# Will this change to a Trainium2 kernel pass its check?

The kernel runs 3 model parts in a row (lintf, moonenc, read2) on the 8 cores of one Trainium2 chip. It is written with Tile and Bass and kept as a source tree under src/, which a build step joins into one file. The check builds it, runs it in the instruction-level simulator with the race detector on, and compares the outputs with a reference. The source before the change passes.

## The change

~~~diff
--- a/src/common/arena.py
+++ b/src/common/arena.py
@@ -16,7 +16,7 @@
     "lintf.sums": (5, 6, 7, 5),
     "lintf.qkv": (2, 3), "lintf.heads": 5,
     "lintf.rows": 4,
-    "lintf.scores": 6, "lintf.state": 7,
+    "lintf.scores": (6, 2), "lintf.state": 7,
     "lintf.mix": (0, 1, 4),
     "lintf.project": (2, 3), "lintf.norm2": (0, 1),
     "lintf.up": (0, 1, 2, 3, 4, 5, 6, 7), "lintf.down": (0, 1, 2, 3),
--- a/src/lintf/attend.py
+++ b/src/lintf/attend.py
@@ -95,8 +95,8 @@
     scores.keep(k, t, 2)
     qkv.rows(k, t, 5)
     scores.keep(k, t, 3)
+    mix.divide(k, t, 0)
     scores.keep(k, t, 4)
-    mix.divide(k, t, 0)
     scores.keep(k, t, 5)
     mix.divide(k, t, 1)
     mix.divide(k, t, 2)
--- a/src/lintf/scores.py
+++ b/src/lintf/scores.py
@@ -1,18 +1,18 @@
 from src.common.arena import PSUM
 from src.common.core import Alu
-from src.lintf.config import HEAD
-BANK, STATE = PSUM["lintf.scores"], PSUM["lintf.state"]
+from src.lintf.config import HEAD, TILES
+BANKS, STATE = PSUM["lintf.scores"], PSUM["lintf.state"]
 PAIRS = 2
 def multiply(k, t, i):
     nc, odd = k.nc, i % 2
     nc.tensor.wait_ge(k.val_a, i + 1)
     if i == 0:
         nc.tensor.wait_ge(k.e0, 1)
-    nc.tensor.wait_ge(k.score_d, i)
+    nc.tensor.wait_ge(k.score_d, i if i < TILES - 1 else 0)
     for h in range(2):
         for n, j in enumerate(range(i - odd, i + 1)):
             at = 128 * ((1 + odd) * h + n)
-            put = nc.tensor.matmul(k.banks[BANK][:, at:at + 128], t.qkT[:, 2, 128 * j:128 * j + 128], t.qkT[:, h, 128 * i:128 * i + 128],
+            put = nc.tensor.matmul(k.banks[BANKS[i // (TILES - 1)]][:, at:at + 128], t.qkT[:, 2, 128 * j:128 * j + 128], t.qkT[:, h, 128 * i:128 * i + 128],
                                    start=True, stop=True)
     put.then_inc(k.score, 1)
     if i < 2 * PAIRS:
@@ -32,7 +32,7 @@
 def keep(k, t, i):
     width = 128 * (1 + i % 2)
     k.nc.vector.wait_ge(k.score, i + 1)
-    src = k.banks[BANK][:, :2 * width].rearrange("p (h t) -> p h t", h=2)
+    src = k.banks[BANKS[i // (TILES - 1)]][:, :2 * width].rearrange("p (h t) -> p h t", h=2)
     mask = k.const.mask[:, 256 - width:].unsqueeze(1).to_broadcast([128, 2, width])
     k.nc.vector.tensor_tensor(t.sT[:, i, :, :width], src, mask, op=Alu.mult).then_inc(k.score_d, 1)
 
--- a/src/schedule.py
+++ b/src/schedule.py
@@ -23,7 +23,7 @@
     fold.selectors(k, lt)
     own.prepare(k)
     out, up, down = lintf_plan.later_loads(lt, ins)
-    weights.run("load_lintf", [lintf_plan.own_loads(lt, ins, k.nc.sync.partition_id()), out, up, constants.late_loads(k.const, ins), moonenc_plan.angle_loads(mt, ins), moonenc_plan.qkvo_loads(mt, ins, 0)])
+    weights.run("load_lintf", [lintf_plan.own_loads(lt, ins, k.nc.sync.partition_id()), out, up, constants.late_loads(k.const, ins), moonenc_plan.angle_loads(mt, ins)])
     lintf.attend_and_share(k, lt)
     constants.turn_late(k)
     lintf.project_and_share(k, lt)
@@ -33,25 +33,25 @@
     (up0, dn0), (up1, dn1) = (moonenc_plan.mlp_loads(mt, ins, l) for l in range(2))
     weights.run("load_table0", [tables[:2]], pace=1)
     table.run(k, rt, 0)
-    weights.run("load_down", [down, tables[6:8], tables[10:11]], pace=2)
+    weights.run("load_down", [down, moonenc_plan.qkvo_loads(mt, ins, 0), tables[10:11]], pace=2)
     lintf.expand_and_share(k, lt, 8)
     lintf.finish(k, lt, 4, lintf.rest(k, lt, 0, 4, 0))
-    weights.run("load_moon0", [up0], pace=3)
+    weights.run("load_table3", [tables[6:8], tables[8:9]], pace=3)
     moonenc.enter_and_share(k, mt, 0, lt.y0[0], lintf.rest(k, lt, 0, 0, 4, mt.x))
     table.run(k, rt, 3)
-    weights.run("load_table4", [tables[8:10], dn0], pace=4)
+    weights.run("load_table4", [tables[9:10], up0], pace=4)
     moonenc.attend_and_share(k, mt, 0, 4)
     y0 = lintf.keep_rows(k, lt, 0)
     table.run(k, rt, 4)
     moonenc.finish(k, mt, 0, lintf.rest(k, lt, 4, 4, 0))
-    weights.run("load_moon1", [moonenc_plan.qkvo_loads(mt, ins, 1), tables[4:6], tables[11:], dn1], pace=5)
+    weights.run("load_moon1", [dn0, moonenc_plan.qkvo_loads(mt, ins, 1), tables[4:6], tables[11:]], pace=5)
     moonenc.enter_and_share(k, mt, 1, mt.x, lintf.rest(k, lt, 8, 4, 1))
     table.run(k, rt, 2)
     moonenc.attend_and_share(k, mt, 1, 4, lambda: lintf.share_rest(k, lt))
     weights.run("load_up1", [up1], pace=6)
     read2.clear(k, rt)
     table.run(k, rt, 5)
-    weights.run("load_table1", [read2_plan.mlp_loads(rt, ins), tables[2:3]], pace=7)
+    weights.run("load_table1", [dn1, read2_plan.mlp_loads(rt, ins), tables[2:3]], pace=7)
     moonenc.finish(k, mt, 1, read2.fold(k, rt, lintf.totals(k, lt)))
     y0 = lintf.keep_rows(k, lt, 1, y0)
     read2.enter_and_share(k, rt, mt)
~~~

## Review

The diff moves weight loads in src/schedule.py between runs, and gives the lintf scores a second PSUM bank. This read starts from the schedule hunk: in what order do the runs, loads and consumers stand in src/schedule.py before the change?

~~~text
$ cat -n src/schedule.py | sed -n '1,75p'
1	from src.common import constants, core, norms, own, stream
2	from src.lintf import fold
3	from src.lintf import layer as lintf
4	from src.lintf import plan as lintf_plan
5	from src.moonenc import layer as moonenc
6	from src.moonenc import plan as moonenc_plan
7	from src.read2 import layer as read2
8	from src.read2 import plan as read2_plan
9	from src.read2 import table
10	def run(tc, ins, outs):
11	    k = core.Core(tc)
12	    k.const, k.norm, k.own = constants.place(k), norms.place(k), own.place(k)
13	    lt, mt, rt = lintf_plan.place(k), moonenc_plan.place(k), read2_plan.place(k)
14	    with tc.manual_schedule():
15	        program(k, lt, mt, rt, ins, outs)
16	    k.close()
17	def program(k, lt, mt, rt, ins, outs):
18	    weights = stream.Stream(k)
19	    tables = read2_plan.table_loads(rt, ins)
20	    weights.run("load_first", lintf_plan.first_loads(lt, ins), queues=lintf_plan.FIRST_QUEUES)
21	    norms.prepare(k)
22	    constants.prepare(k)
23	    fold.selectors(k, lt)
24	    own.prepare(k)
25	    out, up, down = lintf_plan.later_loads(lt, ins)
26	    weights.run("load_lintf", [lintf_plan.own_loads(lt, ins, k.nc.sync.partition_id()), out, up, constants.late_loads(k.const, ins), moonenc_plan.angle_loads(mt, ins), moonenc_plan.qkvo_loads(mt, ins, 0)])
27	    lintf.attend_and_share(k, lt)
28	    constants.turn_late(k)
29	    lintf.project_and_share(k, lt)
30	    lintf.fold_up(k, lt)
31	    moonenc.heads(k, mt)
32	    moonenc.tables(k, mt)
33	    (up0, dn0), (up1, dn1) = (moonenc_plan.mlp_loads(mt, ins, l) for l in range(2))
34	    weights.run("load_table0", [tables[:2]], pace=1)
35	    table.run(k, rt, 0)
36	    weights.run("load_down", [down, tables[6:8], tables[10:11]], pace=2)
37	    lintf.expand_and_share(k, lt, 8)
38	    lintf.finish(k, lt, 4, lintf.rest(k, lt, 0, 4, 0))
39	    weights.run("load_moon0", [up0], pace=3)
40	    moonenc.enter_and_share(k, mt, 0, lt.y0[0], lintf.rest(k, lt, 0, 0, 4, mt.x))
41	    table.run(k, rt, 3)
42	    weights.run("load_table4", [tables[8:10], dn0], pace=4)
43	    moonenc.attend_and_share(k, mt, 0, 4)
44	    y0 = lintf.keep_rows(k, lt, 0)
45	    table.run(k, rt, 4)
46	    moonenc.finish(k, mt, 0, lintf.rest(k, lt, 4, 4, 0))
47	    weights.run("load_moon1", [moonenc_plan.qkvo_loads(mt, ins, 1), tables[4:6], tables[11:], dn1], pace=5)
48	    moonenc.enter_and_share(k, mt, 1, mt.x, lintf.rest(k, lt, 8, 4, 1))
49	    table.run(k, rt, 2)
50	    moonenc.attend_and_share(k, mt, 1, 4, lambda: lintf.share_rest(k, lt))
51	    weights.run("load_up1", [up1], pace=6)
52	    read2.clear(k, rt)
53	    table.run(k, rt, 5)
54	    weights.run("load_table1", [read2_plan.mlp_loads(rt, ins), tables[2:3]], pace=7)
55	    moonenc.finish(k, mt, 1, read2.fold(k, rt, lintf.totals(k, lt)))
56	    y0 = lintf.keep_rows(k, lt, 1, y0)
57	    read2.enter_and_share(k, rt, mt)
58	    read2.gate_and_share(k, rt, 6)
59	    weights.run("load_table1b", [tables[3:4]], pace=8)
60	    table.run(k, rt, 1, range(4))
61	    read2.sum_and_share(k, rt)
62	    table.run(k, rt, 1, range(4, 8))
63	    halves = [(y0[:, 512 * c:512 * c + 512], outs[0][:, 512 * c:512 * c + 512]) for c in range(2)]
64	    read2.read_and_share(k, rt, halves, (mt.y1[:], outs[1]), 8)
65	    read2.finish(k, rt, outs[2], 12)
~~~

The order is printed: lines 20 to 65 of src/schedule.py show each weights.run and the calls that follow it, with qkvo_loads 0, up0, dn0, dn1 and tables[6:9] being moved by the change. The class behind weights is stream.Stream, imported at line 1. How does it choose queues, pace loads and signal readers?

~~~text
$ cat -n src/common/stream.py | sed -n '1,80p'
1	from src.common.core import whole
2	RING = 11
3	class Stream:
4	    def __init__(self, k):
5	        self.k, self.next = k, 0
6	        self.ring = [k.tc.alloc_semaphore(f"load{r}") for r in range(RING)]
7	    def run(self, name, groups, pace=0, queues=()):
8	        k, done, turns = self.k, {}, list(queues)
9	        assert len(groups) <= RING, name
10	        with k.tc.tile_critical(name=name, done=done):
11	            if pace:
12	                k.nc.sync.wait_ge(k.pace, pace)
13	            for group in groups:
14	                sem = self.ring[self.next % RING]
15	                self.next += 1
16	                for _, dst, src in group:
17	                    queue = (k.nc.sync, k.nc.scalar)[turns.pop(0) if turns else 0]
18	                    queue.dma_start(out=dst, in_=src).then_inc(sem, 16)
19	                done[(sem, 16 * len(group))] = [tensor for tensor, _, _ in group]
20	            whole(done)
~~~

stream.py lines 2 to 19 show one ring semaphore of 11 per group, at 16 per transfer, with the pace wait on nc.sync, so the change shifts which groups share a semaphore and what queues behind each pace wait. The loads come from moonenc_plan in src/schedule.py lines 26, 33 and 47. Where are their targets placed?

~~~text
$ cat -n src/moonenc/plan.py | sed -n '1,75p'
1	from src.common.core import BF, F32
2	from src.moonenc.config import KP
3	def place(k):
4	    rows = [(f"w_{n}{l}", "moon", 3328 * j, (KP, 4, 416), BF) for j, n in enumerate("qkv") for l in range(2)]
5	    rows += [(f"w_o{l}", "moon", 9984, (52, 8, 416), BF) for l in range(2)]
6	    for l in range(2):
7	        at = 16640 + 24960 * l
8	        rows += [
9	            (f"w_up{l}", "moon", at, (KP + 1, 4, 1664), BF),
10	            (f"w_dn{l}", "moon", at + 13312, (128, 13, 416), BF),
11	            (f"b_dn{l}", "moon", at + 24128, (1, 416), BF),
12	        ]
13	    return k.arena.place_all("moon", rows + [
14	        ("pT", "live", 0, (128, 4608), BF),
15	        ("turn", "flip", 46400, (96, 4, 8, 16, 2), F32),
16	        ("out", "live", 4096, (52, 8, 3, 96), BF),
17	        ("vB", "flip", 46400, (52, 768), BF),
18	        ("gT", "live", 0, (128, 13, 96), BF),
19	        ("got", "live", 17952, (128, 8, 3, 96), BF),
20	        ("kB", "flip", 51200, (128, 768), BF),
21	        ("qB", "flip", 52736, (128, 768), BF),
22	        ("V", "flip", 54304, (128, 6, 53), BF),
23	        ("mix", "flip", 50496, (128, 6, 52), BF),
24	        ("mixT", "live", 9856, (52, 8, 96), BF),
25	        ("hd_k", "mail", 832, (96, 8, 52), BF),
26	        ("hd_q", "mail", 1664, (96, 8, 52), BF),
27	        ("mixA", "live", 11392, (52, 8, 96), BF),
28	        ("h", "live", 12928, (96, 416), BF),
29	        ("hT", "live", 24896, (128, 4, 96), BF),
30	        ("x", "live", 22848, (96, 416), F32),
31	        ("nm", "live", 24512, (128, 6), BF),
32	        ("inv", "live", 24544, (128, 6), F32),
33	        ("tab", "live", 24576, (96, 2, 16, 2), F32),
34	        ("raw", "live", 22848, (128, 6, 2, 16), BF),
35	        ("y1", "live", 12928, (96, 416), BF),
36	    ])
37	def weight(t, name, l):
38	    return getattr(t, f"{name}{l}")
39	def qkvo_loads(t, ins, l):
40	    out = []
41	    for n in "kqv":
42	        w = weight(t, f"w_{n}", l)
43	        out.append((w, w[:], ins[f"moonenc_w_{n}"][l].rearrange("(p k) n -> p k n", p=KP)))
44	    w = weight(t, "w_o", l)
45	    return out + [(w, w[:], ins["moonenc_w_o"][l].rearrange("(h e) n -> e h n", h=8))]
46	def mlp_loads(t, ins, l):
47	    up, dn, bd = (weight(t, n, l) for n in ("w_up", "w_dn", "b_dn"))
48	    src, parts = ins["moonenc_w_up"][l].rearrange("(p k) n -> p k n", p=KP), [slice(416 * c, 416 * c + 416) for c in range(4)]
49	    return [
50	        *((up, up[:KP, :, cols], src[:, :, cols]) for cols in parts),
51	        (up, up[KP:, 3, :], ins["moonenc_b_up"][l].rearrange("(o n) -> o n", o=1)),
52	    ], [
53	        (dn, dn[:], ins["moonenc_w_down"][l].rearrange("(k p) n -> p k n", p=128)),
54	        (bd, bd[:], ins["moonenc_b_down"][l].rearrange("(o n) -> o n", o=1)),
55	    ]
56	def angle_loads(t, ins):
57	    return [(t.raw, t.raw[:, :, j, :], ins[n].rearrange("(i p) n -> p i n", p=128)) for j, n in enumerate(("moonenc_cos", "moonenc_sin"))]
~~~

moonenc/plan.py lines 4 to 12 show q, k, v and o weights of both layers at the same moon offsets, and up0, dn0, up1, dn1 at fixed moon offsets from 16640; other owners of moon were not shown. place_all at line 13 is the arena's, which the diff names. How do regions and PSUM banks work in src/common/arena.py?

~~~text
$ cat -n src/common/arena.py | sed -n '1,80p'
1	from concourse import mybir
2	BF, F32 = mybir.dt.bfloat16, mybir.dt.float32
3	SIZE = {BF: 2, F32: 4}
4	REGIONS = {
5	    "const": (0, 6400),
6	    "mail": (6400, 3392),
7	    "moon": (9792, 66560),
8	    "table": (76352, 55296),
9	    "flip": (131648, 55296),
10	    "live": (186944, 25888),
11	}
12	TOTAL = 212832
13	BANKS, PAIRED = 8, 4
14	PSUM = {
15	    "lintf.flip": (0, 1),
16	    "lintf.sums": (5, 6, 7, 5),
17	    "lintf.qkv": (2, 3), "lintf.heads": 5,
18	    "lintf.rows": 4,
19	    "lintf.scores": 6, "lintf.state": 7,
20	    "lintf.mix": (0, 1, 4),
21	    "lintf.project": (2, 3), "lintf.norm2": (0, 1),
22	    "lintf.up": (0, 1, 2, 3, 4, 5, 6, 7), "lintf.down": (0, 1, 2, 3),
23	    "lintf.finish": (4, 5), "lintf.rest": (0, 1, 2), "lintf.totals": (0, 1),
24	    "moon.angles": 5, "moon.norm": (7, 5), "moon.k_q": (6, 4), "moon.v": (0, 5), "moon.heads": (1, 7),
25	    "moon.scores": (0, 1),
26	    "moon.rows": 4, "moon.by_token": 7, "moon.weights": (5, 6),
27	    "moon.mix": (7, 0, 4),
28	    "moon.project": (6, 4), "moon.up": (2, 3, 7), "moon.down": (6, 4),
29	    "read.enter": 0, "read.gate": 0, "read.hid": 2, "read.down": (7, 5), "read.sum": 5, "read.roots": 5,
30	    "read.logits": (0, 1, 2, 3), "read.flip": (4, 5), "read.out": (6, 7), "read.merge": (0, 4),
31	    "table": (0, 1, 2, 3),
32	    "idle": 3,
33	}
34	class Arena:
35	    def __init__(self, nc):
36	        self.nc, self.base, self.placed = nc, -(-nc.sbuf_base // 32) * 32, {}
37	        self.slab = nc.sbuf_tensor("slab", [128, TOTAL // 4], F32)
38	        self.slab.__enter__()
39	    def close(self):
40	        self.slab.__exit__(None, None, None)
41	    def place(self, name, region, at, shape, dtype):
42	        first, size = REGIONS[region]
43	        need = SIZE[dtype]
44	        for n in shape[1:]:
45	            need *= n
46	        assert at % 32 == 0 and at + need <= size, f"{name}: {at} + {need} bytes in {region} ({size})"
47	        assert name not in self.placed, name
48	        self.placed[name] = self.nc.alloc_sbuf_tensor_at(name, list(shape), dtype, offset=self.base + first + at)
49	        return self.placed[name]
50	    def place_all(self, prefix, rows):
51	        out = type(prefix, (), {})()
52	        for name, region, at, shape, dtype in rows:
53	            setattr(out, name, self.place(f"{prefix}_{name}", region, at, shape, dtype))
54	        return out
~~~

The places of the moonenc weights are known, but not who else lies on the same bytes; the region name moon and the table and mlp loads of src/schedule.py lines 19 and 54 lead to the other placements. Which rows of src/ are placed in moon, and which place the tables and the read2 mlp weights?

~~~text
$ grep -rnE '"moon"|"w_[a-z0-9_]*"|"tab|table_loads|def mlp_loads|def later_loads|def own_loads' src
src/schedule.py:19:    tables = read2_plan.table_loads(rt, ins)
src/common/arena.py:7:    "moon": (9792, 66560),
src/common/arena.py:8:    "table": (76352, 55296),
src/common/arena.py:31:    "table": (0, 1, 2, 3),
src/moonenc/tail.py:15:        done[(k.mm, 2)] = [weight(t, "w_o", l), t.mixA]
src/moonenc/tail.py:18:        done[(k.mm, 5)] = [weight(t, "w_up", l)]
src/moonenc/tail.py:21:        done[(k.mm, 7)] = [weight(t, "w_dn", l), weight(t, "b_dn", l), t.gT, c.ones]
src/moonenc/mlp.py:9:    w, (first, last) = weight(t, "w_up", l), GROUPS[g]
src/moonenc/mlp.py:29:    w = weight(t, "w_dn", l)
src/moonenc/plan.py:4:    rows = [(f"w_{n}{l}", "moon", 3328 * j, (KP, 4, 416), BF) for j, n in enumerate("qkv") for l in range(2)]
src/moonenc/plan.py:5:    rows += [(f"w_o{l}", "moon", 9984, (52, 8, 416), BF) for l in range(2)]
src/moonenc/plan.py:9:            (f"w_up{l}", "moon", at, (KP + 1, 4, 1664), BF),
src/moonenc/plan.py:10:            (f"w_dn{l}", "moon", at + 13312, (128, 13, 416), BF),
src/moonenc/plan.py:11:            (f"b_dn{l}", "moon", at + 24128, (1, 416), BF),
src/moonenc/plan.py:13:    return k.arena.place_all("moon", rows + [
src/moonenc/plan.py:33:        ("tab", "live", 24576, (96, 2, 16, 2), F32),
src/moonenc/plan.py:44:    w = weight(t, "w_o", l)
src/moonenc/plan.py:46:def mlp_loads(t, ins, l):
src/moonenc/plan.py:47:    up, dn, bd = (weight(t, n, l) for n in ("w_up", "w_dn", "b_dn"))
src/moonenc/enter.py:10:    w = weight(t, ("w_k", "w_q")[n], l)
src/moonenc/enter.py:14:    w = weight(t, "w_v", l)
src/moonenc/enter.py:75:        done[(k.mm, 2)] = [weight(t, "w_k", l), weight(t, "w_q", l)]
src/moonenc/enter.py:76:        done[(k.val, 2)] = [weight(t, "w_v", l)]
src/moonenc/outproj.py:9:    w = weight(t, "w_o", l)
src/read2/plan.py:5:        *((f"tab{q}", "table", 9216 * q, (128, 8, 576), BF) for q in range(PAIRS)),
src/read2/plan.py:8:        ("P", "moon", 0, (128, 3, 512), BF),
src/read2/plan.py:9:        ("PT", "moon", 3072, (128, 3, 4, 128), BF),
src/read2/plan.py:10:        ("acc", "moon", 6144, (128, 576), F32),
src/read2/plan.py:13:        ("diag", "moon", 9600, (128, 8, 128), BF),
src/read2/plan.py:14:        ("w_gu", "moon", 16640, (128, 5, 2, 192), BF),
src/read2/plan.py:15:        ("w_dn", "moon", 20480, (96, 2, 640), BF),
src/read2/plan.py:16:        ("x2", "moon", 23040, (16, 640), BF),
src/read2/plan.py:17:        ("sg", "moon", 24320, (128, 192), F32),
src/read2/plan.py:18:        ("hid", "moon", 25088, (128, 192), BF),
src/read2/plan.py:19:        ("hidT", "moon", 25472, (96, 2, 128), BF),
src/read2/plan.py:22:        ("root", "moon", 27424, (16, 1), F32), ("rK", "moon", 27456, (128, 1), F32),
src/read2/plan.py:23:        ("sq", "moon", 28704, (128, 5, 128), BF),
src/read2/plan.py:24:        ("xK", "moon", 29984, (128, 5, 128), BF),
src/read2/plan.py:26:        ("yA", "moon", 31264, (128, 8, 5, 16), BF),
src/read2/plan.py:29:        ("hf", "moon", 34304, (128, 6, 128), BF),
(79 lines in all)
~~~

Arena lines 34 to 54 place by fixed offset, and arena lines 17 and 21 show bank 2 in lintf.qkv and lintf.project, besides the changed lintf.scores; the moon grep pointed to tail.py line 21 for w_dn. The change puts the dn0 load at load_moon1, after moonenc.finish of layer 0. Does the tail that finish leads to read w_dn0, and with which waits?

~~~text
$ cat -n src/moonenc/tail.py | sed -n '1,60p'
1	from src.common import norms
2	from src.common.core import counts, touch, whole
3	from src.moonenc import mlp, outproj
4	from src.moonenc.plan import weight
5	def run(k, t, l, beside):
6	    done, c, b = {}, k.const, k.banks
7	    with k.tc.tile_critical(name=f"moon_tail{l}", done=done):
8	        touch(k.nc.vector, t.x, t.h, t.hT)
9	        touch(k.nc.scalar, t.hT, t.gT)
10	        touch(k.nc.gpsimd, k.norm.root)
11	        outproj.run(k, t, l)
12	        mlp.run(k, t, l, beside)
13	        norms.finish(k, done, 1, t.h)
14	        counts(done, (k.flip_a, 1))
15	        done[(k.mm, 2)] = [weight(t, "w_o", l), t.mixA]
16	        done[(k.flip, 2)] = [c.ident]
17	        done[(k.flip_d, 1)] = [b[5], c.late_f]
18	        done[(k.mm, 5)] = [weight(t, "w_up", l)]
19	        done[(k.mm_a, 2)] = [b[2]]
20	        done[(k.mm_a, 3)] = [t.hT, b[7]]
21	        done[(k.mm, 7)] = [weight(t, "w_dn", l), weight(t, "b_dn", l), t.gT, c.ones]
22	        done[(k.mm_d, 4 - 2 * l)] = [t.x, k.norm.st]
23	        done[(k.mm_d, 4) if l == 0 else (k.mm, 7)] += [b[4], b[6]]
24	        beside.end(done)
25	        whole(done)
~~~

The moon grep pointed to mlp.py line 29, where w_dn is taken for the down product, beside the done entry in tail.py line 21. What does src/moonenc/mlp.py wait for before it reads w_dn and w_up?

~~~text
$ cat -n src/moonenc/mlp.py | sed -n '1,60p'
1	from src.common.arena import PSUM
2	from src.common.core import Act
3	from src.common.products import product, row_of_ones
4	from src.moonenc import norm, outproj
5	from src.moonenc.config import GROUPS, HALVES, KP, KT, OWN
6	from src.moonenc.plan import weight
7	BANKS = PSUM["moon.down"]
8	def up(k, t, l, g):
9	    w, (first, last) = weight(t, "w_up", l), GROUPS[g]
10	    for m in range(first, last):
11	        rows = [KP] * (KT - 1) + [KP + 1]
12	        steps = [(w[:rows[kk], kk, 128 * m:128 * m + 128], t.hT[:rows[kk], kk, :]) for kk in range(KT)]
13	        put = product(k, k.banks[PSUM["moon.up"][g]][:, OWN * (m - first):OWN * (m - first + 1)], steps)
14	    put.then_inc(k.mm, 1)
15	def gelu(k, t, g):
16	    first, last = GROUPS[g]
17	    k.nc.scalar.wait_ge(k.mm, 3 + g)
18	    k.nc.scalar.activation(t.gT[:, first:last, :].rearrange("p m t -> p (m t)"), k.banks[PSUM["moon.up"][g]][:, :OWN * (last - first)],
19	                           Act.Gelu_apprx_tanh).then_inc(k.mm_a, 1)
20	def run(k, t, l, beside):
21	    nc = k.nc
22	    norm.run(k, t, t.x[:], "moonenc_g_m", l, 0, 0, 0, 0, beside)
23	    norm.ready(k, 0, 0)
24	    nc.scalar.preload_act_table(Act.Gelu_apprx_tanh)
25	    for g in range(3):
26	        up(k, t, l, g)
27	        gelu(k, t, g)
28	    nc.scalar.preload_act_table(Act.Exp if l == 0 else Act.Silu)
29	    w = weight(t, "w_dn", l)
30	    for h, cols in enumerate(HALVES):
31	        out = outproj.out(k, BANKS, h)
32	        product(k, out, [row_of_ones(k, OWN, weight(t, "b_dn", l)[:, cols])], last=False)
33	        for g, (first, last) in enumerate(GROUPS):
34	            nc.tensor.wait_ge(k.mm_a, g + 1)
35	            put = product(k, out, [(t.gT[:, m, :], w[:, m, cols]) for m in range(first, last)], first=False, last=g == 2)
36	        put.then_inc(k.mm, 1)
37	        if l == 0:
38	            nc.vector.wait_ge(k.mm, 6 + h)
39	            outproj.add(k, t, BANKS, h)
~~~

The done maps of stream.py line 19 and tail.py line 21 are what Tile is given, and whole at stream.py line 20 comes from core. Where does src/ define whole, increment or wait on pace, and open tile_critical?

~~~text
$ grep -rnE 'pace|def whole|tile_critical|lintf.plan|"moon", [0-9]' src
src/schedule.py:4:from src.lintf import plan as lintf_plan
src/schedule.py:13:    lt, mt, rt = lintf_plan.place(k), moonenc_plan.place(k), read2_plan.place(k)
src/schedule.py:20:    weights.run("load_first", lintf_plan.first_loads(lt, ins), queues=lintf_plan.FIRST_QUEUES)
src/schedule.py:25:    out, up, down = lintf_plan.later_loads(lt, ins)
src/schedule.py:26:    weights.run("load_lintf", [lintf_plan.own_loads(lt, ins, k.nc.sync.partition_id()), out, up, constants.late_loads(k.const, ins), moonenc_plan.angle_loads(mt, ins), moonenc_plan.qkvo_loads(mt, ins, 0)])
src/schedule.py:34:    weights.run("load_table0", [tables[:2]], pace=1)
src/schedule.py:36:    weights.run("load_down", [down, tables[6:8], tables[10:11]], pace=2)
src/schedule.py:39:    weights.run("load_moon0", [up0], pace=3)
src/schedule.py:42:    weights.run("load_table4", [tables[8:10], dn0], pace=4)
src/schedule.py:47:    weights.run("load_moon1", [moonenc_plan.qkvo_loads(mt, ins, 1), tables[4:6], tables[11:], dn1], pace=5)
src/schedule.py:51:    weights.run("load_up1", [up1], pace=6)
src/schedule.py:54:    weights.run("load_table1", [read2_plan.mlp_loads(rt, ins), tables[2:3]], pace=7)
src/schedule.py:59:    weights.run("load_table1b", [tables[3:4]], pace=8)
src/common/core.py:25:        self.pace = tc.alloc_semaphore("pace")
src/common/core.py:33:def whole(done):
src/common/stream.py:7:    def run(self, name, groups, pace=0, queues=()):
src/common/stream.py:10:        with k.tc.tile_critical(name=name, done=done):
src/common/stream.py:11:            if pace:
src/common/stream.py:12:                k.nc.sync.wait_ge(k.pace, pace)
src/moonenc/tail.py:7:    with k.tc.tile_critical(name=f"moon_tail{l}", done=done):
src/moonenc/plan.py:4:    rows = [(f"w_{n}{l}", "moon", 3328 * j, (KP, 4, 416), BF) for j, n in enumerate("qkv") for l in range(2)]
src/moonenc/plan.py:5:    rows += [(f"w_o{l}", "moon", 9984, (52, 8, 416), BF) for l in range(2)]
src/moonenc/enter.py:54:    with k.tc.tile_critical(name=f"moon_enter{l}", done=done):
src/moonenc/outproj.py:13:            k.nc.tensor.nop().then_inc(k.pace, 1)
src/moonenc/prepare.py:8:    with k.tc.tile_critical(name="moon_tables", done=done):
src/moonenc/prepare.py:23:    with k.tc.tile_critical(name="moon_heads", done=done):
src/moonenc/attend.py:7:    with k.tc.tile_critical(name=f"moon_attend{l}", done=done):
src/moonenc/attend.py:27:            k.nc.tensor.nop().then_inc(k.pace, 1)
src/read2/readout.py:101:    with k.tc.tile_critical(name="read_out", done=done):
src/read2/merge.py:8:    with k.tc.tile_critical(name="read_clear", done=done):
src/read2/merge.py:38:    with k.tc.tile_critical(name="read_merge", done=done):
src/read2/gate.py:32:    nc.tensor.nop().then_inc(k.pace, 1)
src/read2/gate.py:59:    with k.tc.tile_critical(name="read_gate", done=done):
src/read2/plan.py:8:        ("P", "moon", 0, (128, 3, 512), BF),
src/read2/plan.py:9:        ("PT", "moon", 3072, (128, 3, 4, 128), BF),
src/read2/plan.py:10:        ("acc", "moon", 6144, (128, 576), F32),
src/read2/plan.py:13:        ("diag", "moon", 9600, (128, 8, 128), BF),
src/read2/plan.py:14:        ("w_gu", "moon", 16640, (128, 5, 2, 192), BF),
src/read2/plan.py:15:        ("w_dn", "moon", 20480, (96, 2, 640), BF),
src/read2/plan.py:16:        ("x2", "moon", 23040, (16, 640), BF),
(71 lines in all)
~~~

tail.py line 12 and mlp.py lines 29 to 35 show the tail reading w_dn and b_dn, the tensor engine waiting for mm_a before each group and no load semaphore named there. core.py line 33 holds whole; the pace list was cut. Who calls tail.run, who increments k.pace, and who uses score, score_d and the banks of lintf.scores and lintf.qkv?

~~~text
$ grep -rnE 'k\.pace, |tail\.run|def finish\(k, t|\bscore_d\b|k\.score\b|"lintf\.(scores|qkv|project)"|^ *TILES\b.*=|TILES =' src
src/common/arena.py:17:    "lintf.qkv": (2, 3), "lintf.heads": 5,
src/common/arena.py:19:    "lintf.scores": 6, "lintf.state": 7,
src/common/arena.py:21:    "lintf.project": (2, 3), "lintf.norm2": (0, 1),
src/common/core.py:11:    "score", "score_a", "score_d",
src/common/stream.py:12:                k.nc.sync.wait_ge(k.pace, pace)
src/common/own.py:3:TILES, PART, OWN = 6, 16, 96
src/moonenc/layer.py:26:def finish(k, t, l, beside):
src/moonenc/layer.py:27:    tail.run(k, t, l, beside)
src/moonenc/weigh.py:34:    k.nc.tensor.wait_ge(*((k.flip_a, 1), (k.score_d, 5), (k.e2, 1))[g])
src/moonenc/outproj.py:13:            k.nc.tensor.nop().then_inc(k.pace, 1)
src/moonenc/scores.py:14:        k.nc.tensor.wait_ge(k.score_d, i - 1)
src/moonenc/scores.py:18:    put.then_inc(k.score, 1)
src/moonenc/scores.py:20:    k.nc.vector.wait_ge(k.score, i + 1)
src/moonenc/scores.py:21:    softmax.lowest(k, t.nm[:, i:i + 1], k.pairs[PSUM["moon.scores"][i % 2]][:, 128:896]).then_inc(k.score_d, 1)
src/moonenc/scores.py:23:    k.nc.tensor.wait_ge(k.score_d, i + 1)
src/moonenc/attend.py:27:            k.nc.tensor.nop().then_inc(k.pace, 1)
src/moonenc/attend.py:47:def finish(k, t, done):
src/moonenc/attend.py:50:    done[(k.score, TILES)] = [t.got]
src/moonenc/attend.py:51:    done[(k.score_d, TILES)] = [b[2]]
src/read2/layer.py:31:def finish(k, t, out, idle):
src/read2/readout.py:29:    k.nc.tensor.matmul(out, t.hf[:, 4 + g, :], t.last[q][:], start=False, stop=True).then_inc(k.score, 1)
src/read2/readout.py:31:    k.nc.vector.wait_ge(k.score, n + 1)
src/read2/readout.py:32:    softmax.highest(k, t.mx[:, n:n + 1], k.banks[LOGITS[n % 4]]).then_inc(k.score_d, 1)
src/read2/readout.py:149:def finish(k, t, done):
src/read2/readout.py:152:    counts(done, (k.score_d, 12), (k.low, 4), (k.e0, 3), (k.exp, 12), (k.flip_d, 12))
src/read2/readout.py:154:    done[(k.score, 12)] = [t.hf, *t.wide, *t.last]
src/read2/roots.py:16:def finish(k, t, done, bank):
src/read2/gate.py:32:    nc.tensor.nop().then_inc(k.pace, 1)
src/lintf/mix.py:10:    nc.tensor.wait_ge(k.score_d, i + 1)
src/lintf/config.py:4:TILES = 6
src/lintf/layer.py:35:def finish(k, t, idle, beside):
src/lintf/mlp.py:44:                    k.nc.tensor.nop().then_inc(k.pace, 1)
src/lintf/outproj.py:6:BANKS, FLIP_BANKS = PSUM["lintf.project"], PSUM["lintf.norm2"]
src/lintf/outproj.py:16:            k.nc.tensor.nop().then_inc(k.pace, 1)
src/lintf/finish.py:38:        k.nc.tensor.nop().then_inc(k.pace, 1)
src/lintf/scores.py:4:BANK, STATE = PSUM["lintf.scores"], PSUM["lintf.state"]
src/lintf/scores.py:11:    nc.tensor.wait_ge(k.score_d, i)
src/lintf/scores.py:17:    put.then_inc(k.score, 1)
src/lintf/scores.py:34:    k.nc.vector.wait_ge(k.score, i + 1)
src/lintf/scores.py:37:    k.nc.vector.tensor_tensor(t.sT[:, i, :, :width], src, mask, op=Alu.mult).then_inc(k.score_d, 1)
(45 lines in all)
~~~

moonenc/layer.py lines 26 to 27 show finish calling tail.run directly, so tail 0 at src/schedule.py line 46 reads w_dn0 ahead of the new load at line 47. The k.pace increments are printed too. From the attend.py hunk: what stands around score 5, and which banks are released?

~~~text
$ cat -n src/lintf/attend.py | sed -n '50,128p'
50	    mix.flip(k, t, 1)
51	    mix.flip(k, t, 2)
52	def scalar(k, t):
53	    k.nc.scalar.preload_act_table(Act.Exp)
54	    fold.keep_bias(k, t)
55	    fold.weights(k, t, 0)
56	    norm1.evacuate(k, t, 0)
57	    fold.high_parts(k, t)
58	    norm1.evacuate(k, t, 1)
59	    norm1.keep(k, t, 0)
60	    norm1.evacuate(k, t, 2)
61	    for i in range(6):
62	        qkv.low(k, t, i)
63	        if i < 5:
64	            norm1.keep(k, t, i + 1)
65	        qkv.exp(k, t, i)
66	        if i < 3:
67	            norm1.evacuate(k, t, i + 3)
68	        if i >= 2:
69	            qkv.keep(k, t, i - 2)
70	        if i == 4:
71	            scores.keep_state(k, t, 0)
72	    qkv.keep(k, t, 4)
73	    scores.keep_state(k, t, 1)
74	    qkv.keep(k, t, 5)
75	    for g in range(3):
76	        mix.keep(k, t, g)
77	def vector(k, t):
78	    fold.keep_gain(k, t)
79	    fold.weights(k, t, 1)
80	    fold.weights(k, t, 2)
81	    norm1.stats(k, t, 0)
82	    norm1.stats(k, t, 1)
83	    fold.low_parts(k, t)
84	    norm1.stats(k, t, 2)
85	    norm1.stats(k, t, 3)
86	    qkv.rows(k, t, 0)
87	    norm1.stats(k, t, 4)
88	    qkv.rows(k, t, 1)
89	    norm1.stats(k, t, 5)
90	    qkv.rows(k, t, 2)
91	    qkv.rows(k, t, 3)
92	    scores.keep(k, t, 0)
93	    qkv.rows(k, t, 4)
94	    scores.keep(k, t, 1)
95	    scores.keep(k, t, 2)
96	    qkv.rows(k, t, 5)
97	    scores.keep(k, t, 3)
98	    scores.keep(k, t, 4)
99	    mix.divide(k, t, 0)
100	    scores.keep(k, t, 5)
101	    mix.divide(k, t, 1)
102	    mix.divide(k, t, 2)
103	def pool(k, t):
104	    k.nc.gpsimd.memset(t.va[:, :, :, HEAD:], 1.0).then_inc(k.e0, 1)
105	    for i in range(6):
106	        norm1.parts(k, t, i)
107	def finish(k, t, done):
108	    c, n = k.const, k.norm
109	    counts(done, (k.stat, 6), (k.rsq, 30), (k.scaled, 6), (k.shift, 6), (k.e0, 1), (k.mm_a, 3), (k.top, 6), (k.val, 6), (k.val_a, 6), (k.score, 6), (k.e3, 4),
110	           (k.pv_a, 2), (k.score_d, 6), (k.low, 6))
111	    done[(k.flip, 9)] = [*t.x, t.mix, c.ident]
112	    done[(k.mm, 6)] = [t.xT, t.w_g, t.rows, t.pairs]
113	    done[(k.e1, 3)] = [t.g_row, t.b_row, t.b_qkv, t.b6, t.sel, c.ones, *t.w]
114	    done[(k.e2, 4)] = [t.g_cols, t.high, t.low]
115	    done[(k.exp, 6)] = [t.e, t.one]
116	    done[(k.pv, 3)] = [t.sT, t.va, t.qk, t.qkT, t.state, t.six, c.mask]
117	    done[(k.pv_d, 3)] = [n.st, n.mv, n.root, n.power, n.shift]
118	    done[(k.flip_a, 9)] = [t.mixT, *k.banks]
~~~

Tail 0 reads w_dn0 ahead of its load in program order, by src/schedule.py lines 46 and 47 and layer.py line 27. What that ends in depends on how a read of bytes without an earlier write to their own tensor is treated. Which lines of the libraries deal with unwritten or uninitialised memory?

~~~text
$ grep -rnE '[Uu]ninit|[Uu]nwritten|never written|not written|before (it is|being) written|stale|no writer' lib/concourse
(library or docs, not printed)
~~~

attend.py lines 95 to 118 show the vector order around keep 4 and done releasing the banks at flip_a 9; which lintf.qkv reader uses bank 2 last was not shown and stays open. The library grep pointed to timeline_sim.py line 176 and the simulator's check_uninitialized_reads. In lib/concourse, does that check look at the reading tensor or only at whether the bytes were filled?

~~~text
$ grep -rnE 'check_uninitialized_reads|uninitialized read|uninitialized memory|another tensor|read_before_write|read before (any )?write' lib/concourse
(library or docs, not printed)
~~~

bass_interp_rust.pyi line 462 answers the question: with the default setting a read of bytes that are unwritten or belong to another tensor raises. Two hazards were not closed by read lines: bank 2 in lintf.qkv against score 5, and the shared ring semaphores of stream.py line 14. Does the check report the read of w_dn0 in tail 0?

## Verdict

1. The change takes dn0 out of load_table4 (src/schedule.py line 42) and puts it first in load_moon1 (line 47). Before, the load stood ahead of moonenc.finish for layer 0 at line 46; now it stands behind it.
2. moonenc/layer.py lines 26 to 27 send finish to tail.run, and tail.py line 12 runs mlp.run in moon_tail0. mlp.py lines 29 to 35 multiply with b_dn0 and w_dn0; its waits there are mm_a, not a load. tail.py line 21 releases both tensors at mm 7, so the later load likely waits for that release. Pace therefore does not help.
3. Nothing printed writes w_dn0 or b_dn0 before that product. With its default setting, the simulator's check raises when a read meets bytes that are unwritten or were last written through another tensor (bass_interp_rust.pyi lines 461 to 462). This hazard weighs most and likely comes out as a bad read.
4. up0 moves to load_table4, line 42, still ahead of line 46; dn1 moves to line 54, ahead of its finish at line 55; qkvo 0 moves to line 36, ahead of line 40; tables 6 to 8 move to line 39, ahead of line 41. Their program order holds.
5. Score 5 in bank 2 also meets lintf.qkv (arena.py line 17). It waits for val_a 6; whether that covers the bank's last reader was not read. This stays open, likely harmless.
6. The shift of ring semaphores (stream.py line 14) stays open, likely ordered by Tile.

Forecast: bad read.

## The check

~~~text
tile_stack_lintf_moonenc_read2.py: 48 modules, 2148 lines
E   concourse.bass_interp.WorkerFailure: Worker process crashed during simulation: 1 (exit code 1), 2 (exit code 1), 3 (exit code 1), 4 (exit code 1), 5 (exit code 1), 6 (exit code 1), 7 (exit code 1), 8 (exit code 1)
E   Worker 1 raised RuntimeError: Attempt to read data for sbuf tensor timed_kernel/moon_b_dn0_190 (id: 103) accessed memory that's uninitialized [len(self.mem_ids) = 186]
E   caused by RuntimeError: in instruction I-2142: OpDebugInfo(OpDebugInfoData { op_name: None, tensorizer_id: None, filename: Some("tile_stack_lintf_moonenc_read2.py"), lineno: Some(259), bass_funcname: Some("common_products__product"), kernel_name: Some("test_tile_stack_lintf_moonenc_read2:timed_kernel"), 
E   (The other workers' errors are in this exception's `raised`, and on stderr.)
1 failed
~~~

## Finding the cause

The check answered the question: worker 1 raised on moon_b_dn0 as uninitialized in product, the read at mlp.py line 32 within moon_tail0. The stream order of src/schedule.py lets dn0 end load_table4 in place of opening load_moon1, with the same place in the ring of stream.py. Does the kernel pass with dn0 loaded there, the other moves kept?

The message names moon_b_dn0 as uninitialized in an instruction from product. mlp.py line 32 feeds b_dn0 to product before line 35 feeds w_dn0, and mlp.run is called by tail.py line 12 inside moon_tail0. moonenc/layer.py line 27 reaches that tail from moonenc.finish for layer 0 at src/schedule.py line 46. Before the change, load_table4 at line 42 wrote dn0 ahead of it. The changed line 47 puts dn0 in load_moon1, which stands after finish for layer 0, so the program order gives the product no earlier write of b_dn0 to wait for. The pace wait of 5 cannot repair an order in which the reader comes first. The move of dn0 from line 42 to line 47 set it off.

~~~diff
--- a/src/schedule.py
+++ b/src/schedule.py
@@ -39,12 +39,12 @@
     weights.run("load_table3", [tables[6:8], tables[8:9]], pace=3)
     moonenc.enter_and_share(k, mt, 0, lt.y0[0], lintf.rest(k, lt, 0, 0, 4, mt.x))
     table.run(k, rt, 3)
-    weights.run("load_table4", [tables[9:10], up0], pace=4)
+    weights.run("load_table4", [tables[9:10], up0, dn0], pace=4)
     moonenc.attend_and_share(k, mt, 0, 4)
     y0 = lintf.keep_rows(k, lt, 0)
     table.run(k, rt, 4)
     moonenc.finish(k, mt, 0, lintf.rest(k, lt, 4, 4, 0))
-    weights.run("load_moon1", [dn0, moonenc_plan.qkvo_loads(mt, ins, 1), tables[4:6], tables[11:]], pace=5)
+    weights.run("load_moon1", [moonenc_plan.qkvo_loads(mt, ins, 1), tables[4:6], tables[11:]], pace=5)
     moonenc.enter_and_share(k, mt, 1, mt.x, lintf.rest(k, lt, 8, 4, 1))
     table.run(k, rt, 2)
     moonenc.attend_and_share(k, mt, 1, 4, lambda: lintf.share_rest(k, lt))
~~~

The kernel likely passes: dn0 is written ahead of moon_tail0 again, the order of the groups in the ring stays that of the change, and the other moved loads still stand ahead of their readers. The open points are bank 2 at score 5 and the reuse of ring semaphores.

~~~text
tile_stack_lintf_moonenc_read2.py: 48 modules, 2148 lines
Relative error of output 0 in the simulator: 2.978e-03
Relative error of output 1 in the simulator: 3.476e-03
Relative error of output 2 in the simulator: 9.876e-03
1 passed
~~~

The fix was run again with one part left out at a time (lines of the changed kernel):
- src/schedule.py:42: needed; without it: E   concourse.bass_interp.WorkerFailure: Worker process crashed during simulation: 1 (exit code 1), 2 (exit code 1), 3 (exit code 1), 4 (exit code 1), 5 (exit code 1), 6 (exit code 1), 7 (exit code 1)
- src/schedule.py:47: not needed, the check passes without it.

What is left of the fix, which passes:

~~~diff
--- a/src/schedule.py
+++ b/src/schedule.py
@@ -39,7 +39,7 @@
     weights.run("load_table3", [tables[6:8], tables[8:9]], pace=3)
     moonenc.enter_and_share(k, mt, 0, lt.y0[0], lintf.rest(k, lt, 0, 0, 4, mt.x))
     table.run(k, rt, 3)
-    weights.run("load_table4", [tables[9:10], up0], pace=4)
+    weights.run("load_table4", [tables[9:10], up0, dn0], pace=4)
     moonenc.attend_and_share(k, mt, 0, 4)
     y0 = lintf.keep_rows(k, lt, 0)
     table.run(k, rt, 4)
~~~

## Why

The change moves the load of dn0 in src/schedule.py from load_table4 at line 42 to load_moon1 at line 47, behind moonenc.finish for layer 0 at line 46. That call runs moon_tail0, where mlp.py line 32 feeds b_dn0 to product and line 35 feeds w_dn0. The changed kernel stopped with moon_b_dn0 uninitialized in product. Adding dn0 to load_table4 alone made the check pass, with the later load at line 47 left in place, so that later load was not itself the failure. The runs do not show separately whether w_dn0 would also have failed. In these runs, the kernel passed where a load of dn0 stood ahead of moonenc.finish for layer 0, and failed where none did.

Read before the verdict: src/schedule.py:1-75, src/common/stream.py:1-80, src/moonenc/plan.py:1-75, src/common/arena.py:1-80, src/moonenc/tail.py:1-60, src/moonenc/mlp.py:1-60, src/lintf/attend.py:50-128.
